# Will this change to a Trainium2 kernel pass its check?

The kernel runs 3 model parts in a row (sdxl, openelm, qwen317) on the 8 cores of one Trainium2 chip. It is written with Tile and Bass and kept as a source tree under src/, which a build step joins into one file. The check builds it, runs it in the instruction-level simulator with the race detector on, and compares the outputs with a reference. The source before the change passes.

## The change

~~~diff
--- a/src/openelm/plan.py
+++ b/src/openelm/plan.py
@@ -55,7 +55,7 @@
     *[use(f"o_h2T_all{half}", "x_e", [8, 192], "s_red1", ("o_ffn0", "q_in")[half], 1536 * half) for half in range(2)],
     use("o_part_all0", "x_a", [8, 384], "o_in", "o_red0"),
     use("o_part_all1", "x_d", [8, 384], "o_wo", "q_ffn"),
-    use("o_y_all0", "x_b", [8, 384], "q_in", "end"),
+    use("o_y_all0", "x_b", [8, 384], "q_ffn", "end"),
     use("o_y_all1", "x_e", [8, 384], "q_ffn", "end"),
 ]
 
--- a/src/schedule.py
+++ b/src/schedule.py
@@ -85,7 +85,8 @@
     resume(k, "s_red1")
     k.arena.set_banks(tr=(0, 1), mm=(2, 3, 6), bg=(4, 5), wide=(6, 3), acc=(7,), stat=(7,), warm=(7,))
     k.filler.add(ffn.background(k, 0, "bg"))
-    k.filler.take(5)
+    k.filler.take(4)
+    warm(k, 1)
     ffn.reduce(k, 1, y1)
     ffn.send_out(k, 1)
 def openelm(k):
@@ -103,19 +104,19 @@
     o_attn.attend(k)
     at(k, "o_wo")
     o_attn.project(k)
-    k.filler.drain()
+    k.filler.take(3)
     k.nc.gpsimd.memset(k.tile("s_y_all0")[:, 0, 0:1], 0.0)
-    ffn.send_parts(k, 0)
+    ffn.send_part(k, 0, 0)
     k.exchange.settle(2)
     warm(k, 2)
     resume(k, "o_ffn0")
     o_ffn.critical(k, 0, "mm")
-    k.exchange.settle(3)
+    k.filler.drain()
+    ffn.send_part(k, 0, 1)
+    k.exchange.settle(2)
     k.stream.gate(k.exchange.gates())
-    ffn.reduce(k, 0)
-    ffn.send_out(k, 0)
     k.filler.add(o_ffn.background(k, 1, "bg"))
-    k.filler.take(4)
+    k.filler.take(3)
     y1 = o_ffn.begin(k, 0, "wide")
     at(k, "o_red0")
     o_ffn.total(k, 0, y1)
@@ -123,13 +124,14 @@
     q_inputs.run(k, y1)
     k.exchange.settle()
     k.stream.gate(k.exchange.gates(early=True))
-    k.filler.drain()
-    o_ffn.send_parts(k, 1)
+    ffn.reduce(k, 0)
+    k.filler.take(3)
+    ffn.send_out(k, 0)
 def qwen(k):
     at(k, "q_ffn")
     k.arena.set_banks(tr=(0, 1), mm=(2, 3, 6, 7), bg=(4, 5), wide=(0, 1), warm=(4,))
     ffn.store(k, 0)
-    q_ffn.run(k, lambda: None, lambda: k.exchange.to_first("o_y_all0", k.tile("o_y0")[0:64]))
+    q_ffn.run(k, lambda: (k.filler.drain(), o_ffn.send_parts(k, 1)), lambda: k.exchange.to_first("o_y_all0", k.tile("o_y0")[0:64]))
     o_ffn.store(k, 0)
     y2 = q_ffn.begin(k)
     y1 = o_ffn.begin(k, 1, "bg")
--- a/src/sdxl/ffn.py
+++ b/src/sdxl/ffn.py
@@ -37,12 +37,13 @@
     firsts = [hidden(k, 1, half) for half in range(2)]
     parts = [(k.tile(f"s_part1{half}"), half, down(k, 1, half)) for half in range(2)]
     pipeline.mlp(k, banks, [k.whole(n) for n in dict.fromkeys(names)], k.tile("s_hid1"), [k.tile(f"s_act{n}") for n in range(5)], firsts, parts)
-    send_parts(k, 1)
+    for half in range(2):
+        send_part(k, 1, half)
     k.exchange.settle()
-def send_parts(k, par):
-    for half, name in enumerate((f"s_part_all{par}", f"s_part_all{par}:1")):
-        dst = k.tile(f"s_part_all{par}")[64 * half : 64 * half + 64, :, :]
-        k.exchange.scatter(name, k.tile(f"s_part{par}{half}")[:], "R (S q) j c -> S (j q) R c", dst=dst, critical=par == 1)
+def send_part(k, par, half):
+    name = (f"s_part_all{par}", f"s_part_all{par}:1")[half]
+    dst = k.tile(f"s_part_all{par}")[64 * half : 64 * half + 64, :, :]
+    k.exchange.scatter(name, k.tile(f"s_part{par}{half}")[:], "R (S q) j c -> S (j q) R c", dst=dst, critical=par == 1)
 def begin(k, par, group, more=True):
     ps, x2, row = k.bank(group, [P, cfg.QUARTER]), k.tile("s_x2"), bias_row(k, "sdxl_b_down")
     for jj in range(2):
--- a/src/sdxl/oproj.py
+++ b/src/sdxl/oproj.py
@@ -3,7 +3,7 @@
 from src.common.norms import layer_norm_pair
 from src.common.order import warm
 from src.common.rows import affine, halves, project, strides, turned
-from src.common.vectors import LISTS, column, turn
+from src.common.vectors import column
 from src.sdxl import config as cfg
 def row_banks(k):
     return [k.bank("row", [P, 320])[:] for _ in range(2)]
@@ -17,7 +17,7 @@
     for c, out in enumerate(outs):
         chain(nc, out, ((place[:, r % 2, c, :], got[:, r, :]) for r in range(8)), first=False)
     h2, h2T = k.tile("s_h2"), k.tile("s_h2T")
-    layer_norm_pair(k, halves(h2), outs, cfg.EPS, "s_ln2", lambda: warm(k, 3), lambda: [*map(lambda which: turn(k, which), LISTS), warm(k, 3)], True)
+    layer_norm_pair(k, halves(h2), outs, cfg.EPS, "s_ln2", lambda: warm(k, 3), lambda: warm(k, 6), True)
     for out, ps in zip(halves(x1), outs):
         nc.scalar.copy(out, ps)
     view, tmp = (lambda t: t[:].rearrange("p m (j i) -> p m j i", j=2)), k.tile("s_ln2_t")
--- a/src/sdxl/plan.py
+++ b/src/sdxl/plan.py
@@ -18,9 +18,9 @@
     region("vectors_rows", [128], BF16, "start", "s_oproj"),
     region("vectors3_rows", [384], BF16, "start", "s_oproj"),
     region("vectors5_rows", [640], BF16, "start", "s_oproj"),
-    region("vectors", [11], F32, "s_oproj", "q_in"),
-    region("vectors3", [15], F32, "s_oproj", "q_in"),
-    region("vectors5", [40], F32, "s_oproj", "s_ln3"),
+    region("vectors", [11], F32, "s_attn", "q_in"),
+    region("vectors3", [15], F32, "s_attn", "q_in"),
+    region("vectors5", [40], F32, "s_attn", "s_ln3"),
     region("bias_rows", [3, 1280], BF16, "start", "q_in"),
     region("group_sums", [3, 128], F32, "start", "end"),
     region("sums_tmp", [64], F32, "start", "start"),
@@ -39,7 +39,7 @@
     *[region(f"s_wcq{j}{part}", [2 + part, 1280], BF16, "start", "s_cq", ("s_attn", "s_oproj")[j * part]) for j in range(2) for part in range(2)],
     *[region(f"s_wco{j}{part}", [2 + part, 1280], BF16, "s_attn", "s_co", "s_oproj") for j in range(2) for part in range(2)],
     *[region(f"s_w{n}{j}", [5, 640], BF16, "s_oproj", "o_wo") for n in ("gate", "up") for j in range(2)],
-    *[region(f"s_wdown{n}", [3 - n, 1280], BF16, "s_cq", "o_wo", ("s_cq", "s_ffn1")[n]) for n in range(2)],
+    *[region(f"s_wdown{n}", [3 - n, 1280], BF16, "s_cq", "o_ffn0", ("s_cq", "s_ffn1")[n]) for n in range(2)],
 ]
 WORK = [
     *[region(f"s_xt{t}", [1280], BF16, "start", "s_ln1") for t in range(2)],
@@ -80,11 +80,11 @@
     *[region(f"s_h3T{n}", [10, 32 if n == "0" else 16], BF16, "s_ln3", "s_red1") for n in ("10", "11", "0")],
     *[region(f"s_act{n}", [256], BF16, "s_ffn1", "o_wo") for n in range(5)],
     region("s_hid1", [5, 256], BF16, "s_ffn1", "s_ffn1"),
-    region("s_hid0", [5, 256], BF16, "s_red1", "o_wo"),
+    region("s_hid0", [5, 256], BF16, "s_red1", "o_ffn0"),
     *[region(f"s_part1{half}", [4, 320], BF16, "s_ffn1", "o_qkv") for half in range(2)],
     *[region(f"s_part0{half}", [4, 320], BF16, "s_red1", "q_in") for half in range(2)],
     region("s_y1", [320], BF16, "s_red1", "o_red0"),
-    region("s_begun0", [320], F32, "s_ln3", "o_red0"),
+    region("s_begun0", [320], F32, "s_ln3", "q_in"),
     region("s_y0", [320], BF16, "o_ffn0", "q_ffn"),
 ]
 BUFFERS = [region(name, [n], BF16, "start", "end") for name, n in (("x_a", 3072), ("x_b", 3072), ("x_c", 2560), ("x_d", 3072), ("x_e", 3072), ("x_f", 2560))]
@@ -96,7 +96,7 @@
     *[use(f"s_h3T_all1{half}", "x_d", [8, 160], "s_oproj", "s_ffn1", 1280 * half) for half in range(2)],
     use("s_h3T_all0", "x_c", [8, 320], "s_oproj", "o_wo"),
     use("s_part_all1", "x_a", [8, 320], "s_cq", "s_red1"),
-    use("s_part_all0", "x_b", [8, 320], "s_co", "o_red0"),
+    use("s_part_all0", "x_b", [8, 320], "s_co", "q_in"),
     use("s_y_all1", "x_f", [8, 320], "s_oproj", "o_attn"),
     use("s_y_all0", "x_f", [8, 320], "o_wo", "end"),
 ]
--- a/src/sdxl/selfattn.py
+++ b/src/sdxl/selfattn.py
@@ -1,4 +1,4 @@
-from src.common import pipeline
+from src.common import pipeline, vectors
 from src.common.core import ACT, ALU, BF16, P, X
 from src.common.order import warm
 from src.sdxl.qkv import keys, values
@@ -64,6 +64,8 @@
             mix(k, 2 * n - 1, outs)
         if n - 1 in LAST:
             finish(k, LAST[n - 1], outs)
+            for which in vectors.LISTS:
+                vectors.turn(k, which)
     lines(k, 0)
     mix(k, 8, outs)
     mix(k, 9, outs)
~~~

## Review

The change moves exchanges of s_part_all0 and s_y_all0 later. What do lines 1 to 80 of src/schedule.py show about the order of stages before the change?

~~~text
$ cat -n src/schedule.py | sed -n '1,80p'
1	from src.common import consts, vectors
2	from src.common.arena import Arena
3	from src.common.core import Core
4	from src.common.exchange import Exchange
5	from src.common.order import Filler, warm
6	from src.common.pipeline import Sems
7	from src.common.stages import AT
8	from src.common.stream import Stream
9	from src.openelm import attn as o_attn
10	from src.openelm import ffn as o_ffn
11	from src.openelm import inputs as o_inputs
12	from src.openelm import load as o_load
13	from src.openelm import plan as o_plan
14	from src.openelm import qkv as o_qkv
15	from src.qwen317 import ffn as q_ffn
16	from src.qwen317 import inputs as q_inputs
17	from src.qwen317 import load as q_load
18	from src.qwen317 import plan as q_plan
19	from src.sdxl import ckv, crossattn, ffn, ln1, load, oproj, qkv, selfattn
20	from src.sdxl import config as cfg
21	from src.sdxl.plan import REGIONS, USES
22	LOADS = [
23	    "s_wk", "s_wv", "s_mem", "s_wq", "s_wo", "s_wckv",
24	    *[f"s_w{n}{j}{part}" for n in ("cq", "co") for part in range(2) for j in range(2)],
25	    *[f"s_w{n}{j}" for n in ("gate", "up", "down") for j in range(2)],
26	    "o_wq0", "o_wq1", "o_wkv", "o_wo0", "o_wo1", "o_wo2", *[f"o_w{n}{c}" for n in ("gate", "up", "down") for c in range(2)],
27	    *[f"q_wgate{j}" for j in range(6)], *[f"q_wup{j}" for j in range(6)], *[f"q_wdown{n}{m}" for n in range(2) for m in range(6)],
28	]
29	def at(k, stage):
30	    k.arena.now = AT[stage]
31	    k.stream.pump()
32	def resume(k, stage, early=False, behind=None):
33	    k.stream.gate([[*gate, *filter(None, [behind])] for gate in k.exchange.gates(early)])
34	    at(k, stage)
35	def sdxl(k):
36	    load.columns(k)
37	    k.find_index()
38	    load.x_tiles(k)
39	    consts.early(k, cfg.EPS)
40	    qkv.prepare(k)
41	    load.pad(k)
42	    k.exchange.open(sends=19)
43	    consts.moves(k)
44	    consts.sums(k)
45	    small = vectors.load(k) + load.own_rows(k)
46	    k.later = o_load.rope_inputs(k) + o_load.mask_inputs(k) + o_load.gains(k)
47	    k.nc.gpsimd.tensor_copy(k.tile("s_cols32")[:], k.tile("s_cols")[:])
48	    k.stream.pump(until="s_wq")
49	    k.stream.small = small
50	    k.arena.set_banks(tr=(0, 1, 6, 7), warm=(5,))
51	    at(k, "s_ln1")
52	    k.stream.flush()
53	    warm(k, 20)
54	    ln1.run(k)
55	    at(k, "s_qkv")
56	    k.arena.set_banks(tr=(0, 1), mm=(2, 3, 4, 5), acc=(6, 7), stat=(7,), row=(2, 3, 4, 5), wide_row=(2, 4), warm=(6,))
57	    qkv.run(k)
58	    at(k, "s_attn")
59	    selfattn.attend(k)
60	    k.arena.now = AT["s_ckv"]
61	    ckv.project(k)
62	    issued = k.nc.gpsimd.memset(k.tile("mark")[:], 0.0)
63	    k.exchange.settle(2)
64	    x1 = oproj.begin(k)
65	    resume(k, "s_oproj", behind=issued)
66	    oproj.self_out(k, x1)
67	    k.exchange.settle()
68	    at(k, "s_cq")
69	    crossattn.queries(k)
70	    at(k, "s_cattn")
71	    crossattn.attend(k)
72	    at(k, "s_co")
73	    oproj.cross_out(k)
74	    at(k, "s_ln3")
75	    ffn.norm_and_gather(k)
76	    resume(k, "s_ffn1")
77	    k.arena.set_banks(tr=(0, 1), mm=(4, 5, 2, 3), wide=(6,), stat=(7,), warm=(7,))
78	    o_load.rope(k)
79	    o_load.mask(k)
80	    q_inputs.place(k)
~~~

Lines 1 to 80 show the stage order through s_ffn1. What do the remaining lines of src/schedule.py show about the openelm and qwen stages, and which fillers, settles and sends do they hold?

~~~text
$ cat -n src/schedule.py | sed -n '80,159p'
80	    q_inputs.place(k)
81	    ffn.keep(k, 0, ffn.begin(k, 0, "mm", more=False))
82	    y1 = ffn.begin(k, 1, "wide")
83	    warm(k, 7)
84	    ffn.critical(k, "mm")
85	    resume(k, "s_red1")
86	    k.arena.set_banks(tr=(0, 1), mm=(2, 3, 6), bg=(4, 5), wide=(6, 3), acc=(7,), stat=(7,), warm=(7,))
87	    k.filler.add(ffn.background(k, 0, "bg"))
88	    k.filler.take(5)
89	    ffn.reduce(k, 1, y1)
90	    ffn.send_out(k, 1)
91	def openelm(k):
92	    k.arena.now = AT["o_in"]
93	    o_load.pad(k)
94	    k.stream.pump()
95	    ffn.store(k, 1)
96	    k.nc.gpsimd.memset(k.tile("o_V")[:, :, :, 64:65], 1.0)
97	    o_inputs.run(k)
98	    at(k, "o_qkv")
99	    o_qkv.run(k)
100	    at(k, "o_kv")
101	    o_qkv.share_kv(k)
102	    resume(k, "o_attn", early=True)
103	    o_attn.attend(k)
104	    at(k, "o_wo")
105	    o_attn.project(k)
106	    k.filler.drain()
107	    k.nc.gpsimd.memset(k.tile("s_y_all0")[:, 0, 0:1], 0.0)
108	    ffn.send_parts(k, 0)
109	    k.exchange.settle(2)
110	    warm(k, 2)
111	    resume(k, "o_ffn0")
112	    o_ffn.critical(k, 0, "mm")
113	    k.exchange.settle(3)
114	    k.stream.gate(k.exchange.gates())
115	    ffn.reduce(k, 0)
116	    ffn.send_out(k, 0)
117	    k.filler.add(o_ffn.background(k, 1, "bg"))
118	    k.filler.take(4)
119	    y1 = o_ffn.begin(k, 0, "wide")
120	    at(k, "o_red0")
121	    o_ffn.total(k, 0, y1)
122	    at(k, "q_in")
123	    q_inputs.run(k, y1)
124	    k.exchange.settle()
125	    k.stream.gate(k.exchange.gates(early=True))
126	    k.filler.drain()
127	    o_ffn.send_parts(k, 1)
128	def qwen(k):
129	    at(k, "q_ffn")
130	    k.arena.set_banks(tr=(0, 1), mm=(2, 3, 6, 7), bg=(4, 5), wide=(0, 1), warm=(4,))
131	    ffn.store(k, 0)
132	    q_ffn.run(k, lambda: None, lambda: k.exchange.to_first("o_y_all0", k.tile("o_y0")[0:64]))
133	    o_ffn.store(k, 0)
134	    y2 = q_ffn.begin(k)
135	    y1 = o_ffn.begin(k, 1, "bg")
136	    o_ffn.total(k, 1, y1)
137	    k.nc.vector.tensor_copy(k.tile("o_y1")[0:64], y1)
138	    warm(k, 12)
139	    k.exchange.to_first("o_y_all1", k.tile("o_y1")[0:64])
140	    o_ffn.store(k, 1, "sa", behind=[*k.exchange.waits, *k.stream.sections])
141	    at(k, "q_out")
142	    q_ffn.finish(k, y2)
143	    q_ffn.store(k)
144	def run_all(tc, ins, outs):
145	    k = Core(tc, ins, outs)
146	    with tc.sbuf_pool(name="arena", bufs=1) as sbuf, tc.psum_pool(name="banks", bufs=1) as psum, tc.manual_schedule():
147	        k.arena = Arena(sbuf, psum, REGIONS + o_plan.REGIONS + q_plan.REGIONS, USES + o_plan.USES + q_plan.USES)
148	        loads = {**load.weights(k), **o_load.weights(k), **q_load.weights(k)}
149	        k.stream = Stream(k, [(name, loads[name]) for name in LOADS])
150	        k.exchange, k.filler, k.sems = Exchange(k), Filler(), Sems(k)
151	        sdxl(k)
152	        openelm(k)
153	        qwen(k)
154	        k.exchange.close()
~~~

The rest of src/schedule.py shows settle(2), settle(3) and settle() around the sends, and its imports name src/common/exchange.py. How does the exchange count sends, order them, and make waits and gates?

~~~text
$ cat -n src/common/exchange.py | sed -n '1,63p'
1	from concourse import mybir
2	from concourse.replica_groups import get_cc_xor_peer_info
3	from src.common.core import CORES
4	GROUPS = [list(range(CORES))]
5	PIECES = {"s_op_all": 2, "s_part_all1": 2, "s_part_all0": 2, "q_part_all": 2}
6	class Exchange:
7	    def __init__(self, k):
8	        self.k, self.block, self.cc, self.sems, self.flying, self.sent, self.arrivals = k, None, None, {}, [], {}, []
9	        self.waits = []
10	    def open(self, sends):
11	        uses = self.k.arena.uses.values()
12	        names = [f"{u.name}:{n}" if n else u.name for u in uses for n in range(PIECES.get(u.name, 1))]
13	        tiles = [self.k.tile(n) for n in dict.fromkeys(u.buffer for u in uses)]
14	        self.block = self.k.tc.collective(replica_groups=GROUPS, shared_outs=[t[:] for t in tiles], sems=len(names) + sends)
15	        self.cc = self.block.__enter__()
16	        self.sems, self.local = dict(zip(names, self.cc.sems)), list(self.cc.sems[len(names) :])
17	    def settle(self, count=None):
18	        now, self.flying = (self.flying, []) if count is None else (self.flying[:count], self.flying[count:])
19	        for name, local, inc, src in now:
20	            assert self.k.arena.regions[name].last >= self.k.arena.now, f"{name} is gone, its packets may not be"
21	            self.sent[local] = self.cc.wait_inc(local, inc, acquire_for_writing=[src], block_collective=True)
22	            self.waits.append(self.sent[local].ins)
23	    def gates(self, early=False):
24	        waits, self.arrivals = self.arrivals, []
25	        sent = [self.sent.get(local, arrival) for local, arrival in waits]
26	        return sent, sent if early else [arrival for _, arrival in waits]
27	    def close(self):
28	        self.settle()
29	        assert not self.local, f"{len(self.local)} sends less than planned"
30	        self.block.__exit__(None, None, None)
31	    def _broadcast(self, name, src, dst, critical, **form):
32	        dst, local = self.k.tile(name)[:] if dst is None else dst, self.local.pop()
33	        inc = self.cc.remote_dma_broadcast_einops(dst, src, remote_sem=self.sems[name], local_sem=local, **form)
34	        self._announce(name, inc, local, self.k.nc.gpsimd.remote_dma_broadcast_local_sem_inc, src, dst, critical)
35	    def _announce(self, name, inc, local, local_inc, src, dst, critical=True):
36	        source = next(n for n, t in self.k.tiles.items() if t.tensor.name == src.tensor.name)
37	        self.flying.append((source, local, local_inc, src))
38	        arrival = self.cc.wait_inc(self.sems[name], inc, acquire=[dst])
39	        self.waits.append(arrival.ins)
40	        if critical:
41	            self.arrivals.append((local, arrival))
42	    def gather(self, name, src, pattern, dst=None, critical=True):
43	        self._broadcast(name, src, dst, critical, repeat=pattern)
44	    def scatter(self, name, src, pattern, dst=None, critical=True):
45	        self._broadcast(name, src, dst, critical, rearrange=pattern)
46	    def swap(self, name, src):
47	        dst, sem, local = self.k.tile(name)[:], self.sems[name], self.local.pop()
48	        for arm in self.k.tc.SwitchCoreId([mybir.EngineType.Pool], n=128):
49	            peer = get_cc_xor_peer_info(arm.logical, 1)
50	            engines = bin(peer.peer_dma_mask).count("1")
51	            self.cc.remote_dma(dst, src, remote_sem=sem, local_sem=local, pid=peer.peer_pid, routing_id=peer.peer_routing_id, dma_engine_mask=peer.peer_dma_mask)
52	        self._announce(name, engines, local, engines, src, dst)
53	    def to_first(self, name, src):
54	        dst, sem = self.k.tile(name)[0 : src.shape[0]], self.sems[name]
55	        for arm in self.k.tc.SwitchCoreId([mybir.EngineType.Pool], n=128):
56	            rank = arm.logical % CORES
57	            if rank:
58	                peer = get_cc_xor_peer_info(arm.logical, rank)
59	                self.cc.remote_dma(dst[:, rank, :], src, remote_sem=sem, pid=peer.peer_pid, routing_id=peer.peer_routing_id, dma_engine_mask=peer.peer_dma_mask)
60	            else:
61	                peers = [get_cc_xor_peer_info(arm.logical + r, r) for r in range(1, CORES)]
62	                self.k.nc.gpsimd.tensor_copy(dst[:, 0, :], src)
63	                self.cc.wait_inc(sem, sum(bin(p.peer_dma_mask).count("1") for p in peers), acquire=[dst])
~~~

The change splits send_parts in src/sdxl/ffn.py. Where do background, reduce, send_out and store read and write?

~~~text
$ cat -n src/sdxl/ffn.py | sed -n '1,75p'
1	from src.common import mlp, pipeline
2	from src.common.core import ACT, P
3	from src.common.linear import chain
4	from src.common.norms import layer_norm_pair
5	from src.common.order import warm
6	from src.common.rows import halves, strides, turned
7	from src.common.vectors import bias_row, column
8	from src.sdxl import config as cfg
9	def norm_and_gather(k):
10	    x2, h3 = k.tile("s_x2"), k.tile("s_h3")
11	    layer_norm_pair(k, halves(h3), halves(x2), cfg.EPS, "s_ln3", lambda: warm(k, 3), lambda: warm(k, 6))
12	    turn = turned(k, strides(h3, 5))[:].rearrange("p m (j h r q) -> p (m j) h r q", j=2, h=2, r=2)
13	    tmp = k.tile("s_ln3_t")
14	    view = lambda ap: ap.rearrange("p k (h q) -> p k h q", q=16)
15	    for name, halves_of in (("10", slice(0, 1)), ("11", slice(1, 2)), ("0", slice(0, 2))):
16	        own, par, n = k.tile(f"s_h3T{name}"), int(name[0]), 16 * (halves_of.stop - halves_of.start)
17	        gain, bias = (column(k, f"sdxl_{v}_m", "vectors5").unsqueeze(2).to_broadcast([P, 10, n]) for v in "gb")
18	        k.nc.vector.tensor_mul(view(tmp[:, :, 0:n]), turn[:, :, halves_of, par, :], view(gain))
19	        k.nc.vector.tensor_add(own[:], tmp[:, :, 0:n], bias)
20	        k.exchange.gather(f"s_h3T_all{name}", own[:].rearrange("p k n -> p (k n)"), "R p c -> S p R c", critical=par == 1)
21	    k.exchange.settle()
22	def hidden(k, par, half=None):
23	    hT = k.tile("s_h3T_all0" if half is None else f"s_h3T_all1{half}")
24	    lo, tokens = (0, 256) if half is None else (128 * half, 128)
25	    own = lambda t: t[..., lo : lo + tokens]
26	    rhs = lambda n: hT[:, :, 16 * n : 16 * n + 16] if half is not None else hT[:, :, n * 32 : (n + 1) * 32].rearrange("p r (h q) -> p h r q", h=2)
27	    weight = lambda i, n, cols: k.tile(f"s_w{('gate', 'up')[i]}{n % 2}")[:, n // 2, cols]
28	    acts, bias = [own(k.tile(f"s_act{n}")) for n in range(5)], tuple(column(k, f"sdxl_b_{n}") for n in ("gate", "up"))
29	    return k.tile(f"s_hid{par}")[:, :, lo : lo + tokens], tokens, cfg.KT, rhs, weight, range(0, cfg.HID, P), ACT.Gelu_apprx_tanh, acts, bias
30	def down(k, par, half):
31	    hid, part = k.tile(f"s_hid{par}"), k.tile(f"s_part{par}{half}")
32	    lhs = lambda mt: hid[:, mt, half * P : (half + 1) * P]
33	    rhs = lambda c, mt: k.tile(f"s_wdown{mt // 3}")[:, mt % 3, c * 320 : (c + 1) * 320]
34	    return [part[:, j, :] for j in range(4)], lhs, rhs, cfg.HT, cfg.QUARTER
35	def critical(k, banks):
36	    names = ["s_h3T_all10", "s_hid1", *(f"s_w{n}{j}" for n in ("gate", "up", "down") for j in range(2))]
37	    firsts = [hidden(k, 1, half) for half in range(2)]
38	    parts = [(k.tile(f"s_part1{half}"), half, down(k, 1, half)) for half in range(2)]
39	    pipeline.mlp(k, banks, [k.whole(n) for n in dict.fromkeys(names)], k.tile("s_hid1"), [k.tile(f"s_act{n}") for n in range(5)], firsts, parts)
40	    send_parts(k, 1)
41	    k.exchange.settle()
42	def send_parts(k, par):
43	    for half, name in enumerate((f"s_part_all{par}", f"s_part_all{par}:1")):
44	        dst = k.tile(f"s_part_all{par}")[64 * half : 64 * half + 64, :, :]
45	        k.exchange.scatter(name, k.tile(f"s_part{par}{half}")[:], "R (S q) j c -> S (j q) R c", dst=dst, critical=par == 1)
46	def begin(k, par, group, more=True):
47	    ps, x2, row = k.bank(group, [P, cfg.QUARTER]), k.tile("s_x2"), bias_row(k, "sdxl_b_down")
48	    for jj in range(2):
49	        k.nc.tensor.matmul(ps[:], k.spread[:, 2 * par + jj, :], x2[:, jj * 320 : (jj + 1) * 320], start=jj == 0, stop=False)
50	    for j4 in range(4):
51	        k.nc.tensor.matmul(ps[32 * j4 : 32 * j4 + 32, :], k.ones[0:1, 0:32], row[:, j4 * 320 : (j4 + 1) * 320], start=False, stop=not more)
52	    return ps
53	def keep(k, par, ps):
54	    k.nc.scalar.copy(k.tile(f"s_begun{par}")[:], ps[:])
55	def reduce(k, par, ps=None):
56	    got, y, begun = k.tile(f"s_part_all{par}"), k.tile(f"s_y{par}"), ps is not None
57	    ps = ps if begun else k.bank("wide", [P, cfg.QUARTER])
58	    chain(k.nc, ps[:], ((k.by_piece[:], got[:, r, :]) for r in range(8)), first=not begun)
59	    if begun:
60	        k.nc.vector.tensor_copy(y[:], ps[:])
61	    else:
62	        k.nc.vector.tensor_add(y[:], ps[:], k.tile(f"s_begun{par}")[:])
63	def send_out(k, par):
64	    k.exchange.to_first(f"s_y_all{par}", k.tile(f"s_y{par}")[:])
65	def store(k, par, engines="s"):
66	    every = k.tile(f"s_y_all{par}")
67	    rows = k.outs[0].rearrange("(h s q r) n -> r h q s n", h=2, s=8, r=2)
68	    for j4 in range(4):
69	        for half in range(2):
70	            at = 32 * j4 + 16 * half
71	            k.store(rows[par, half, :, :, j4 * 320 : (j4 + 1) * 320], every[at : at + 16, :, :], engines[half % len(engines)])
72	def background(k, par, banks):
73	    yield from mlp.hidden(k, banks, *hidden(k, par))
74	    for half in range(2):
75	        yield from mlp.down(k, banks, *down(k, par, half))
~~~

Line 132 of src/schedule.py hands lambdas to q_ffn.run, and the change puts the filler drain and o_ffn.send_parts into the first one. When does src/qwen317/ffn.py call each lambda, and which exchanges stand around them?

~~~text
$ cat -n src/qwen317/ffn.py | sed -n '1,42p'
1	from src.common import pipeline
2	from src.common.core import ACT, P
3	from src.common.linear import chain
4	from src.qwen317 import config as cfg
5	from src.qwen317.inputs import residual
6	def weight(k, which, n, cols):
7	    j, m = (n % 4, n // 4) if n < 12 else (4, n - 12) if n < 15 else (5, 0)
8	    return k.tile(f"q_w{('gate', 'up')[which]}{j}")[:, m, cols]
9	TURNS = [[0, 4, 8], [1, 5, 9], [2, 6, 10], [3, 7, 11], [12, 13, 14, 15]]
10	def run(k, between, loaded):
11	    hT, hid = k.tile("q_hT_all"), k.tile("q_hid")
12	    rhs = lambda n: hT[:, :, 16 * n : 16 * n + 16]
13	    acts = [k.tile(f"q_act{n}") for n in range(6)]
14	    tiles = lambda name: [k.tile(f"q_w{name}{j}") for j in range(6)]
15	    first = (hid, P, cfg.KT, rhs, lambda i, n, cols: weight(k, i, n, cols), cfg.MTS, ACT.Silu, acts)
16	    pipeline.gates(k, "mm", [k.whole("q_hT_all"), *tiles("gate")], first, TURNS)
17	    between()
18	    parts, downs = [], [k.tile(f"q_wdown{n}{mt}") for n in range(2) for mt in range(6)]
19	    for n in range(2):
20	        part = k.tile(f"q_part{n}")
21	        down = lambda c, mt, n=n: downs[6 * n + mt][:, 512 * c : 512 * c + 512]
22	        parts.append((part, ([part[:, c, :] for c in range(2)], lambda mt: hid[:, mt, :], down, len(cfg.MTS), 512)))
23	    pipeline.ups(k, "mm", [k.whole("q_hT_all"), hid, *tiles("up"), *downs], first, TURNS, parts, 2)
24	    k.nc.gpsimd.tensor_copy(k.tile("q_loaded")[0:1, :], hT[0:1, 0, 0:1])
25	    k.nc.gpsimd.tensor_copy(k.tile("q_loaded")[0:1, :], downs[-1][0:1, 0:1])
26	    loaded()
27	    for n, name in enumerate(("q_part_all", "q_part_all:1")):
28	        src = k.tile(f"q_part{n}")[:].rearrange("p c n -> p (c n)").rearrange("p (j n) -> p j n", n=cfg.PIECE)
29	        k.exchange.scatter(name, src, "R (S q) j c -> S (j q) R c", dst=k.tile("q_part_all")[64 * n : 64 * n + 64, :, :])
30	def begin(k):
31	    ps = k.bank("wide", [P, cfg.PIECE])
32	    residual(k, ps)
33	    return ps
34	def finish(k, ps):
35	    nc, got, y = k.nc, k.tile("q_part_all"), k.tile("q_y")
36	    chain(nc, ps[:], ((k.ident[:], got[:, r, :]) for r in range(8)), first=False)
37	    nc.vector.tensor_copy(y[:], ps[:])
38	    k.exchange.to_first("q_y_all", y[:])
39	def store(k):
40	    every, rows = k.tile("q_y_all"), k.outs[2].rearrange("(s q) n -> q s n", s=8)
41	    for j in range(8):
42	        k.store(rows[:, :, j * cfg.PIECE : (j + 1) * cfg.PIECE], every[16 * j : 16 * j + 16, :, :], "sa"[j % 2])
~~~

The change moves the openelm background and its sends. Which tiles do background, begin, total and send_parts in src/openelm/ffn.py touch?

~~~text
$ cat -n src/openelm/ffn.py | sed -n '1,35p'
1	from src.common import mlp, pipeline
2	from src.common.core import ACT, P
3	from src.common.linear import chain
4	from src.openelm import config as cfg
5	def parts(k, half):
6	    hT, hid, part = k.tile(f"o_h2T_all{half}"), k.tile(f"o_hid{half}"), k.tile(f"o_part{half}")
7	    rhs = lambda n: hT[:, :, 16 * n : 16 * n + 16]
8	    weight = lambda i, n, cols: k.tile(f"o_w{('gate', 'up')[i]}{n % 4 // 2}")[:, n % 2, n // 4, cols]
9	    down = lambda c, mt: k.tile(f"o_wdown{mt // 2}")[:, mt % 2, cfg.PIECE * c : cfg.PIECE * (c + 1)]
10	    acts = [k.tile(f"o_act{n}") for n in range(4)]
11	    first = (hid, P, cfg.KT, rhs, weight, cfg.MTS, ACT.Silu, acts)
12	    return first, ([part[:, j, :] for j in range(4)], lambda mt: hid[:, mt, :], down, 4, cfg.PIECE)
13	def critical(k, half, banks):
14	    first, second = parts(k, half)
15	    reads = [k.whole(n) for n in (f"o_h2T_all{half}", f"o_hid{half}", *(f"o_w{n}{j}" for n in ("gate", "up", "down") for j in range(2)))]
16	    pipeline.mlp(k, banks, reads, first[0], first[7], [first], [(k.tile(f"o_part{half}"), 0, second)])
17	    send_parts(k, half)
18	def background(k, half, banks):
19	    first, second = parts(k, half)
20	    yield from mlp.hidden(k, banks, *first)
21	    yield from mlp.down(k, banks, *second)
22	def send_parts(k, half):
23	    part = k.tile(f"o_part{half}")
24	    k.exchange.scatter(f"o_part_all{half}", part[:], "R (S q) j c -> S (j q) R c", dst=k.tile(f"o_part_all{half}")[0:64, :, :], critical=half == 0)
25	def begin(k, half, group):
26	    ps = k.bank(group, [P, cfg.PIECE])[0:64]
27	    k.nc.tensor.matmul(ps, k.tile("o_pick")[:, half, :], k.tile("o_x1")[:], start=True, stop=False)
28	    return ps
29	def total(k, half, ps):
30	    got = k.tile(f"o_part_all{half}")
31	    chain(k.nc, ps, ((k.ident[0:64, 0:64], got[0:64, r, :]) for r in range(8)), first=False)
32	def store(k, half, engines="s", behind=()):
33	    every, rows = k.tile(f"o_y_all{half}"), k.outs[1].rearrange("(h s q) n -> h q s n", h=2, s=8)
34	    for j in range(4):
35	        k.store(rows[half, :, :, j * cfg.PIECE : (j + 1) * cfg.PIECE], every[16 * j : 16 * j + 16, :, :], engines[j % len(engines)], () if j else behind)
~~~

The sdxl and openelm backgrounds come from mlp.hidden and mlp.down. How many yields do these give in src/common/mlp.py?

~~~text
$ cat -n src/common/mlp.py | sed -n '1,25p'
1	from src.common.core import ALU, P
2	from src.common.linear import chain
3	def hidden(k, banks, hid, tokens, kts, rhs, weight, mts, act, acts, bias=None):
4	    nc = k.nc
5	    for mt, at in enumerate(mts):
6	        gate, kw = k.bank(banks, [P, tokens]), {}
7	        chain(nc, gate[:], ((weight(0, n, slice(at, at + P)), rhs(n)) for n in range(kts)))
8	        if bias is not None:
9	            kw["bias"] = bias[0][:, mt : mt + 1]
10	        nc.scalar.activation(acts[mt][:], gate[:], act, **kw)
11	        yield
12	    for mt, at in enumerate(mts):
13	        up = k.bank(banks, [P, tokens])
14	        chain(nc, up[:], ((weight(1, n, slice(at, at + P)), rhs(n)) for n in range(kts)))
15	        if bias is None:
16	            nc.vector.tensor_mul(hid[:, mt, :], up[:], acts[mt][:])
17	        else:
18	            nc.vector.scalar_tensor_tensor(out=hid[:, mt, :], in0=up[:], scalar=bias[1][:, mt : mt + 1], in1=acts[mt][:], op0=ALU.add, op1=ALU.mult)
19	        yield
20	def down(k, banks, outs, lhs, rhs, mts, cols, engines="av"):
21	    for c, out in enumerate(outs):
22	        ps = k.bank(banks, [P, cols])
23	        chain(k.nc, ps[:], ((lhs(mt), rhs(c, mt)) for mt in range(mts)))
24	        k.copy(engines[c % len(engines)], out, ps[:])
25	        yield
~~~

q_inputs.run stands between o_ffn.total and the moved reduce. Which exchanges, banks and filler calls does src/qwen317/inputs.py hold?

~~~text
$ cat -n src/qwen317/inputs.py | sed -n '1,34p'
1	from src.common.core import P
2	from src.common.norms import rms_split
3	from src.common.rows import strides, turned
4	from src.common.vectors import column
5	from src.qwen317 import config as cfg
6	def moves():
7	    out, at = {}, 0
8	    while at < 2048:
9	        src = at % 1536
10	        n = min(256 - at % 256, 384 - src % 384)
11	        out.setdefault((at % 256, src % 384, n), []).append((at // 256, src // 384))
12	        at += n
13	    return sorted(out.items())
14	def place(k):
15	    k.nc.gpsimd.memset(k.tile("q_place")[:], 0.0)
16	    for n, (_, blocks) in enumerate(moves()):
17	        for to, frm in blocks:
18	            k.nc.gpsimd.tensor_copy(k.tile("q_place")[0:64, n, 16 * to : 16 * to + 16], k.ident[0:64, 16 * frm : 16 * frm + 16])
19	def residual(k, ps):
20	    y = k.tile("o_y0")[0:64]
21	    for n, ((to, frm, count), _) in enumerate(moves()):
22	        assert n or (to, count) == (0, cfg.PIECE)
23	        k.nc.tensor.matmul(ps[:, to : to + count], k.tile("q_place")[0:64, n, :], y[:, frm : frm + count], start=n == 0, stop=False)
24	def run(k, total):
25	    nc, y, h, w = k.nc, k.tile("o_y0")[0:64], k.tile("q_h")[0:64], k.tile("q_weigh")[0:64]
26	    parts = [(w[:, 0, :], slice(0, 128)), (w[:, 1, :], slice(128, 384))]
27	    rms_split(k, h, total, cfg.EPS, cfg.WIDTH, parts, "q_rms", copy=y, meanwhile=lambda: k.filler.take(1))
28	    hT, ps, gain = k.tile("q_hT"), turned(k, [*strides(h, 3), h[:, 0:P]]), column(k, "qwen317_g_m", "vectors3").rearrange("p (m j) -> p m j", j=5)
29	    src = ps[:].rearrange("p m (j n) -> p m j n", j=4)
30	    out = hT[:, 0:12, :].rearrange("p (m j) q -> p m j q", m=3)
31	    nc.vector.tensor_mul(out, src[:, 0:3], gain[:, :, 0:4].unsqueeze(3).to_broadcast([P, 3, 4, 16]))
32	    nc.vector.tensor_mul(hT[:, 12:15, :], src[:, 0:3, 0, :], gain[:, :, 4:5].to_broadcast([P, 3, 16]))
33	    nc.vector.tensor_scalar_mul(hT[:, 15, :], src[:, 3, 1, :], column(k, "qwen317_g_m"))
34	    k.exchange.gather("q_hT_all", hT[:].rearrange("p n q -> p (n q)"), "R p c -> S p R c")
~~~

background of src/sdxl/ffn.py yields 5 + 5 + 4 + 4 units by src/common/mlp.py. Which lines of src/ name the filler, meanwhile or set_banks?

~~~text
$ grep -rnE 'filler|meanwhile|set_banks|"wide"' src
src/sdxl/ffn.py:57:    ps = ps if begun else k.bank("wide", [P, cfg.QUARTER])
src/qwen317/inputs.py:27:    rms_split(k, h, total, cfg.EPS, cfg.WIDTH, parts, "q_rms", copy=y, meanwhile=lambda: k.filler.take(1))
src/qwen317/ffn.py:31:    ps = k.bank("wide", [P, cfg.PIECE])
src/schedule.py:50:    k.arena.set_banks(tr=(0, 1, 6, 7), warm=(5,))
src/schedule.py:56:    k.arena.set_banks(tr=(0, 1), mm=(2, 3, 4, 5), acc=(6, 7), stat=(7,), row=(2, 3, 4, 5), wide_row=(2, 4), warm=(6,))
src/schedule.py:77:    k.arena.set_banks(tr=(0, 1), mm=(4, 5, 2, 3), wide=(6,), stat=(7,), warm=(7,))
src/schedule.py:82:    y1 = ffn.begin(k, 1, "wide")
src/schedule.py:86:    k.arena.set_banks(tr=(0, 1), mm=(2, 3, 6), bg=(4, 5), wide=(6, 3), acc=(7,), stat=(7,), warm=(7,))
src/schedule.py:87:    k.filler.add(ffn.background(k, 0, "bg"))
src/schedule.py:88:    k.filler.take(5)
src/schedule.py:106:    k.filler.drain()
src/schedule.py:117:    k.filler.add(o_ffn.background(k, 1, "bg"))
src/schedule.py:118:    k.filler.take(4)
src/schedule.py:119:    y1 = o_ffn.begin(k, 0, "wide")
src/schedule.py:126:    k.filler.drain()
src/schedule.py:130:    k.arena.set_banks(tr=(0, 1), mm=(2, 3, 6, 7), bg=(4, 5), wide=(0, 1), warm=(4,))
src/schedule.py:150:        k.exchange, k.filler, k.sems = Exchange(k), Filler(), Sems(k)
src/common/arena.py:64:    def set_banks(self, **groups):
src/common/norms.py:9:def layer_norm_pair(k, outs, xs, eps, tag, early=None, meanwhile=None, in_psum=False):
src/common/norms.py:26:    if meanwhile:
src/common/norms.py:27:        meanwhile()
src/common/norms.py:28:def rms_split(k, out, x, eps, width, parts, tag, gain=None, copy=None, meanwhile=None):
src/common/norms.py:45:    if meanwhile:
src/common/norms.py:46:        meanwhile()
src/openelm/inputs.py:18:    ps = k.bank("wide", [128, cfg.PIECE])
src/openelm/inputs.py:21:    rms_split(k, h[:], ps[:], cfg.EPS, cfg.WIDTH, [(k.sums[32], slice(0, cfg.PIECE))], "o_rms1", k.tile("o_row_g_a")[:], meanwhile=lambda: k.filler.take(1))
src/openelm/attn.py:22:    k.filler.take(1)
src/openelm/attn.py:34:    k.filler.take(1)
src/openelm/attn.py:37:    out = k.bank("wide", [P, cfg.PIECE])
src/openelm/attn.py:50:    rms_split(k, h2[:], out[:], cfg.EPS, cfg.WIDTH, [(k.sums[32], slice(0, cfg.PIECE))], "o_rms2", k.tile("o_row_g_m")[:], meanwhile=lambda: k.filler.take(1))
src/openelm/qkv.py:5:    ps = k.bank("wide", [P, 320])
src/openelm/qkv.py:18:    k.filler.take(1)
src/openelm/qkv.py:44:    k.filler.take(2)
src/openelm/qkv.py:50:    k.filler.take(1)
~~~

The hazards are s_part00 unready at its send, x_b shared by s_part_all0 and o_y_all0 across cores, x_e views kept by generators, and Pool order of waits. Which lib lines define wait_inc and block_collective?

~~~text
$ grep -rnE 'def wait_inc|block_collective|acquire_for_writing' lib/concourse
(library or docs, not printed)
~~~

Ahead of the send of s_part00 the filler takes likely sum to 4 + 8 + 3 = 15, the 8 units from seven lines of src/openelm, against 5 + 5 + 4 = 14 needed by s_part00. The grep in lib pointed to lib/concourse/tile.py lines 727 to 806. Does wait_inc without block_collective hold Pool?

~~~text
$ cat -n lib/concourse/tile.py | sed -n '727,806p'
(library or docs, not printed)
~~~

By the docstring of wait_inc in lib/concourse/tile.py, a wait_inc on one of the block's own slots (not a kept one) without block_collective runs no instruction itself; later accesses on this core to the buffers in acquire= are held until the data has arrived, as are some other instructions listed there. Whether the 15 filler units and the settle(2) order hold depends on the takes and gathers in src/openelm/attn.py. Are the takes at lines 22 and 34 unconditional, and how many sends does project leave flying?

~~~text
$ cat -n src/openelm/attn.py | sed -n '10,57p'
10	    banks = [k.bank("mm", [P, 256]) for _ in range(3)]
11	    for u in range(3):
12	        nc.tensor.matmul(banks[u][:], k.ident[:], mask[:], start=True, stop=False)
13	    for u in range(3):
14	        q = QT[:64, 4 * u : 4 * u + 4, :].rearrange("e h n -> e (h n)")
15	        nc.tensor.matmul(banks[u][:], q, kvT[:64, :, 32 * u : 32 * u + 32], start=False, stop=True)
16	    vT, got = k.tile("o_vT"), kvT[64:128, :, :].rearrange("p r (u n) -> p r u n", u=3)
17	    nc.gpsimd.tensor_copy(vT[64:128, :, :].rearrange("p u (r n) -> p r u n", n=32), got)
18	    for u in range(3):
19	        nc.vector.tensor_reduce(out=small[:, u : u + 1], in_=banks[u][:], axis=X, op=ALU.max, negate=True)
20	        nc.scalar.activation(k.tile(f"o_p{u}")[:], banks[u][:], ACT.Exp, bias=small[:, u : u + 1], scale=1.0)
21	    turn_values(k)
22	    k.filler.take(1)
23	    outs = k.bank("acc", [P, 3, 65])
24	    for u in range(3):
25	        tr = k.bank("tr", [P, 2, P], BF16)
26	        for kt in range(2):
27	            nc.tensor.transpose(tr[:, kt, :], k.tile(f"o_p{u}")[:, kt * P : (kt + 1) * P], k.ident[:])
28	        k.copy("vav"[u], pT[:, 2 * u : 2 * u + 2, :], tr[:])
29	    for u in range(3):
30	        for kt in range(2):
31	            nc.tensor.matmul(outs[:, u, :], pT[:, 2 * u + kt, :], V[:, kt, u, :], start=kt == 0, stop=kt == 1)
32	    nc.vector.reciprocal(small[:, 4:7], outs[:, :, 64])
33	    nc.vector.tensor_mul(mix[:], outs[:, :, 0:64], small[:, 4:7].unsqueeze(2).to_broadcast([P, 3, 64]))
34	    k.filler.take(1)
35	def project(k):
36	    nc, mix, mT = k.nc, k.tile("o_mix"), k.tile("o_mixT")
37	    out = k.bank("wide", [P, cfg.PIECE])
38	    rows(k, out, False)
39	    ps = k.bank("tr", [P, 3, P], BF16)
40	    for u in range(3):
41	        nc.tensor.transpose(ps[:64, u, :], mix[:, u, :], k.ident[:])
42	    src = ps[:64, :, :].rearrange("p u (t s n) -> p (u t) s n", s=2, n=32)
43	    nc.vector.tensor_copy(mT[0:64, :, :], src[:, :, 0, :])
44	    nc.scalar.copy(mT[64:128, :, :], src[:, :, 1, :])
45	    for t in range(6):
46	        for j in range(4):
47	            rhs = k.tile(f"o_wo{t // 2}")[:, t % 2, cfg.PIECE * j : cfg.PIECE * (j + 1)]
48	            nc.tensor.matmul(out[32 * j : 32 * j + 32, :], mT[:, t, :], rhs, start=False, stop=t == 5)
49	    h2 = k.tile("o_h2")
50	    rms_split(k, h2[:], out[:], cfg.EPS, cfg.WIDTH, [(k.sums[32], slice(0, cfg.PIECE))], "o_rms2", k.tile("o_row_g_m")[:], meanwhile=lambda: k.filler.take(1))
51	    k.exchange.settle()
52	    src = turned(k, strides(h2, 3))[:].rearrange("p m (j h q) -> p m j h q", j=4, h=2)
53	    for half in range(2):
54	        hT = k.tile(f"o_h2T{half}")
55	        k.copy("va"[half], hT[:].rearrange("p (m j) q -> p m j q", m=3), src[:, :, :, half, :])
56	        k.exchange.gather(f"o_h2T_all{half}", hT[:].rearrange("p n q -> p (n q)"), "R p c -> S p R c", critical=half == 0)
57	    nc.scalar.copy(k.tile("o_x1")[:], out[:])
~~~

src/openelm/attn.py lines 22 and 34 are unconditional, and lines 53 to 56 leave two sends flying. The named accesses of s_part_all0 sit in src/sdxl/ffn.py reduce and of o_y_all0 in to_first at src/schedule.py line 132; is a peer's issue ordered behind rank 0's read, or does the check report the x_b accesses as unordered?

## Verdict

1. The change moves ffn.reduce(k, 0), which reads s_part_all0 in x_b, from before the q_hT_all gather to after it, and starts o_y_all0 in x_b at q_ffn.
2. Before, rank 0's reduce matmuls stood ahead of its q_hT gather. A peer's Pool copies q_hT_all into q_loaded (src/qwen317/ffn.py line 24) before loaded() sends o_y_all0, so that arrival likely ordered the write behind the read.
3. Now rank 0 sends q_hT before its reduce. Its next send, o_part1, follows the drain and so the reduce, but the wait_inc for o_part_all1, on one of the block's own slots and without block_collective, runs no instruction itself (lib/concourse/tile.py lines 745 to 746); its reader o_ffn.total(k, 1, y1) comes after the peer's to_first. No line read orders a peer's write to columns of x_b behind rank 0's read: the hazard likely fires.
4. Filler: takes 4 + 1 + 1 + 2 + 1 + 1 + 1 + 1 + 3 = 15, against 5 + 5 + 4 = 14 for s_part00; the context of the takes in src/openelm/qkv.py was not read.
5. settle(2) first covers the two o_h2T sends of src/openelm/attn.py lines 53 to 56, then s_part00 and o_part0; settle() at q_in covers s_part01, which lives until q_in.
6. x_e: the late hidden unit precedes o_part1, which precedes every peer's o_y1, so likely ordered.
7. The tr rotation in ckv and oproj and the SBUF packing stay open. The x_b race weighs most.

Forecast: data race.

## The check

~~~text
tile_stack_sdxl_openelm_qwen317.py: 37 modules, 1696 lines
E   concourse.bass_interp.WorkerRaceCondition: Worker process crashed during simulation: 1 (exit code 1)
E   Worker 1 raised bass_rust.RaceCondition: Multi-core race on x_b_142: prior op issued by core 0, current op issued by core 2 (detected on core 0)
E   WRITE(x_b_142) without proper synchronization with prior op READ(x_b_142) which is core 0 PE instruction #2198, but this WRITE is only synchronized with core 0 PE instructions through #2192.
E   Prior Instruction I-2753 :  PE Matmult out=[dt.float32@wide_157_2750_set:[[320, 128], [1, 320]]] in=[dt.bfloat16@x_b_142_set+640:[[3072, 128], [1, 320]], dt.bfloat16@by_piece_133_set:[[128, 128], [1, 128]]] start_tensor_calc=False stop_tensor_calc=False tile_size=(128, 128) tile_position=(0, 0) ldweights=False  layer=timed_kernel
E   Current Instruction I-3383 :  PL RemoteDMAHostgenTriggerAnt wait:S[monotonic_255]>=R[Pool_monotonic_255_cnt] out=[dt.bfloat16@x_b_142_set+768:[[3072, 64], [1, 384]]] in=[dt.bfloat16@o_y0_2709_set:[[384, 64], [1, 384]]] local_sem_update=SyncUpdate(sync_type='semaphore', id=183, ant_name='DMAHOSTGEN3_88', update_mode='sem-add-imm', update_value=16, update_reg=None) dma_engine_masks=[65535] alu_ops=[0] n_srcs=[1] n_dsts=[1] dst_core_ids=[4] dst_routing_ids=[0] dst_write_sems=[134] dst_write_sem_names=['collective_18_88'] src_core_ids=[256] src_read_sems=[256] src_read_sem_names=['']  layer=timed_kernel
E   Prior READ AP: PhysicalAccessPattern(ap=[[3072, 128], [1, 320]], offset=640, dtype=dt.bfloat16, dynamic_ap_info=None, memref='x_b_142', memsetref='x_b_142_set', shape_register=None, bass_ap=None)
E   Current WRITE AP: PhysicalAccessPattern(ap=[[3072, 64], [1, 384]], offset=768, dtype=dt.bfloat16, dynamic_ap_info=None, memref='x_b_142', memsetref='x_b_142_set', shape_register=None, bass_ap=None)
E   Shadow view of prior READ:574
E   Shadow view of current WRITE:2015
E   Prior Instruction Traceback:
E     File "test_sim_stack_sdxl_openelm_qwen317.py", line 1161, in test_tile_stack_sdxl_openelm_qwen317
E       _rtest()
E     File "test_sim_stack_sdxl_openelm_qwen317.py", line 867, in test_tile_stack_sdxl_openelm_qwen317
E       _ret = tile_stack_sdxl_openelm_qwen317_kernel(tc, ins, outs)
E     File "src/main.py:8, in tile_stack_sdxl_openelm_qwen317_kernel
E       schedule__run_all(tc, ins, outs)
E     File "src/schedule.py:154, in schedule__run_all
E       schedule__openelm(k)
E     File "src/schedule.py:127, in schedule__openelm
E       sdxl_ffn__reduce(k, 0)
E     File "src/sdxl/ffn.py:59, in sdxl_ffn__reduce
E       common_linear__chain(k.nc, ps[:], ((k.by_piece[:], got[:, r, :]) for r in range(8)), first=not begun)
E     File "src/common/linear.py:4, in common_linear__chain
E       made = nc.tensor.matmul(out, lhsT, rhs, start=first and n == 0, stop=n == len(pairs) - 1)
E   Current Instruction Traceback:
E     File "test_sim_stack_sdxl_openelm_qwen317.py", line 1161, in test_tile_stack_sdxl_openelm_qwen317
E       _rtest()
E     File "test_sim_stack_sdxl_openelm_qwen317.py", line 867, in test_tile_stack_sdxl_openelm_qwen317
E       _ret = tile_stack_sdxl_openelm_qwen317_kernel(tc, ins, outs)
E     File "src/main.py:8, in tile_stack_sdxl_openelm_qwen317_kernel
E       schedule__run_all(tc, ins, outs)
E     File "src/schedule.py:155, in schedule__run_all
E       schedule__qwen(k)
E     File "src/schedule.py:134, in schedule__qwen
E       qwen317_ffn__run(k, lambda: (k.filler.drain(), openelm_ffn__send_parts(k, 1)), lambda: k.exchange.to_first("o_y_all0", k.tile("o_y0")[0:64]))
E     File "src/qwen317/ffn.py:26, in qwen317_ffn__run
E       loaded()
E     File "src/schedule.py:134, in <lambda>
E       qwen317_ffn__run(k, lambda: (k.filler.drain(), openelm_ffn__send_parts(k, 1)), lambda: k.exchange.to_first("o_y_all0", k.tile("o_y0")[0:64]))
E     File "src/common/exchange.py:59, in to_first
E       self.cc.remote_dma(dst[:, rank, :], src, remote_sem=sem, pid=peer.peer_pid, routing_id=peer.peer_routing_id, dma_engine_mask=peer.peer_dma_mask)
E     File "concourse/tile.py", line 1128, in remote_dma
1 failed
~~~

## Finding the cause

The check answers that x_b is a data race: core 2 writes o_y_all0 into core 0. Does a Pool copy of o_part_all1 ahead of loaded() order that write?

The message names x_b: PE Matmult #2198 of core 0, from ffn.reduce(k, 0) at src/schedule.py line 127, reads s_part_all0, and core 2's to_first of o_y_all0, from loaded() at src/qwen317/ffn.py line 26, writes there while ordered behind core 0's PE through #2192 alone. The Pool copy into q_loaded at src/qwen317/ffn.py line 24 carries the arrival of q_hT_all, and the change moved the reduce behind the q_hT gather, so that arrival no longer covers the read. The send of o_part1 does follow the reduce on core 0: its copies wait for PE matmuls of the drain, which stand behind the reduce. Nothing on core 2's Pool waits for that arrival before loaded(). A Pool copy of one element of o_part_all1 makes it wait.

~~~diff
--- a/src/qwen317/ffn.py
+++ b/src/qwen317/ffn.py
@@ -23,6 +23,7 @@
     pipeline.ups(k, "mm", [k.whole("q_hT_all"), hid, *tiles("up"), *downs], first, TURNS, parts, 2)
     k.nc.gpsimd.tensor_copy(k.tile("q_loaded")[0:1, :], hT[0:1, 0, 0:1])
     k.nc.gpsimd.tensor_copy(k.tile("q_loaded")[0:1, :], downs[-1][0:1, 0:1])
+    k.nc.gpsimd.tensor_copy(k.tile("q_loaded")[0:1, :], k.tile("o_part_all1")[0:1, 0, 0:1])
     loaded()
     for n, name in enumerate(("q_part_all", "q_part_all:1")):
         src = k.tile(f"q_part{n}")[:].rearrange("p c n -> p (c n)").rearrange("p (j n) -> p j n", n=cfg.PIECE)
~~~

The race on x_b should be gone, because each peer's Pool then waits for core 0's o_part1 before it sends o_y0. The kernel likely passes; the remaining risk is a second unordered access that the first exception hid, likely on x_e.

~~~text
tile_stack_sdxl_openelm_qwen317.py: 37 modules, 1697 lines
Relative error of output 0 in the simulator: 5.028e-03
Relative error of output 1 in the simulator: 6.243e-03
Relative error of output 2 in the simulator: 7.350e-03
1 passed
~~~

## Why

The change moved ffn.reduce(k, 0), whose PE matmuls read s_part_all0 in x_b, behind q_inputs.run, which gathers q_hT_all. In src/qwen317/ffn.py a Pool copy from q_hT_all into q_loaded precedes loaded(), where peers send o_y_all0 into core 0's x_b. The failing run named both accesses: core 2's write was synchronized with core 0's PE through #2192, and the read was #2198. The patch added only a Pool copy from o_part_all1 ahead of loaded(), and the check passed; core 0 sends o_part1 after the drain, which follows its reduce.

In these runs, the reuse of x_b held where core 0 traced its reduce before a send whose arrival a peer's Pool copy read ahead of to_first, and raced where q_hT_all, sent before the reduce, was the only arrival from core 0 that the copies into q_loaded read.

Read before the verdict: src/schedule.py:1-80, src/schedule.py:80-159, src/common/exchange.py:1-63, src/sdxl/ffn.py:1-75, src/qwen317/ffn.py:1-42, src/openelm/ffn.py:1-35, src/common/mlp.py:1-25, src/qwen317/inputs.py:1-34, lib/concourse/tile.py:727-806, src/openelm/attn.py:10-57.
